# Will this change to a Trainium2 kernel pass its check?

The kernel runs 3 model parts in a row (whispd, granmoe, helium) on the 8 cores of one Trainium2 chip. It is written with Tile and Bass and kept as a source tree under src/, which a build step joins into one file. The check builds it, runs it in the instruction-level simulator with the race detector on, and compares the outputs with a reference. The source before the change passes.

## The change

~~~diff
--- a/src/granmoe/experts.py
+++ b/src/granmoe/experts.py
@@ -14,6 +14,7 @@
     seen = {(w, block(e, w, slot)) for w in ("wg", "wu") for slot in order[: order.index(slots[0])]}
     for slot in slots:
         if e == 0:
+            wait(k, k.pe, ("cache.copied", 1), ("cache.copied_dve", 2))
             tokens.ready(k, k.pe, slot)
         for w, bank, done, used in (("wg", 4, "moe.g", "moe.silu"), ("wu", 6, "moe.u", "moe.hid")):
             if slot == order[0] and e >= 2:
--- a/src/granmoe/loads.py
+++ b/src/granmoe/loads.py
@@ -19,5 +19,6 @@
         rows, step = k.ins["granmoe_w_down"][e].rearrange("(p c) n -> p c n", c=4), 1 if (e, "wd") in TRICKLE else 4
         for c in range(0, 4, step):
             out.append(Load(f"wd{e}.{c}", getattr(k.t, f"wd{e}")[:, c : c + step, :], rows[:, c : c + step, :], (), step == 1))
-    return out
+    early = next(i for i, load in enumerate(out) if load.name.startswith("wg2"))
+    return out[:early], out[early:]
 
--- a/src/helium/attend.py
+++ b/src/helium/attend.py
@@ -8,24 +8,24 @@
 from src.helium.qkv import sparse
 def scores(k):
     t = k.t
-    wait(k, k.pe, ("hel.dve", 4), ("hel.act", 5))
+    wait(k, k.pe, ("hel.dve", 5), ("hel.act", 5))
     out = k.ps[2][0:PAIRS, 0:KEYS]
     chain(k.pe, out, [(t.q_sparse[:, PAIRS * b : PAIRS * b + PAIRS], t.keys_t[:, b, 0:KEYS]) for b in range(B)], opens=True).then_inc(k.sem("hel.pe"), 1)
 def soft(k):
     t, d, out = k.t, k.sem("hel.dve"), k.ps[2][0:PAIRS, 0:KEYS]
     wait(k, k.dve, ("hel.pe", 7))
     softmax.negated_max(k.dve, t.hel_max[:], out).then_inc(d, 1)
-    wait(k, k.act, ("hel.dve", 5))
+    wait(k, k.act, ("hel.dve", 6))
     k.act.activation(out=t.weights[:], in_=out, func=FN.Exp, bias=t.hel_max[:, 0:1], accum_out=t.hel_sum[:]).then_inc(k.sem("hel.act"), 1)
     wait(k, k.dve, ("hel.act", 6))
     k.dve.reciprocal(out=t.hel_sum[:], in_=t.hel_sum[:]).then_inc(d, 1)
-    k.dve.wait_ge(d, 6)
+    k.dve.wait_ge(d, 7)
     k.dve.tensor_scalar(out=t.shares[:], in0=t.weights[:], scalar1=t.hel_sum[:, 0:1], scalar2=None, op0=MUL).then_inc(d, 1)
-    k.dve.wait_ge(d, 7)
+    k.dve.wait_ge(d, 8)
     k.dve.tensor_scalar(out=t.newest[:], in0=t.batch[:], scalar1=t.weights[:, E : E + 1], scalar2=t.hel_sum[:, 0:1], op0=MUL, op1=MUL).then_inc(d, 1)
 def turned(k):
     t = k.t
-    wait(k, k.pe, ("hel.dve", 8), ("hel.act", 3))
+    wait(k, k.pe, ("hel.dve", 9), ("hel.act", 3))
     turn(k.pe, [(k.pb[3][:, 0:PAIRS], t.shares[:, 0:E]), (k.pb[3][0:B, PAIRS : 2 * PAIRS], t.newest[:])], t.ident).then_inc(k.sem("hel.pe"), 1)
     wait(k, k.dve, ("hel.pe", 8))
     k.dve.tensor_copy(out=sparse(t.p_sparse), in_=k.pb[3][:, 0:PAIRS].rearrange("s (g b) -> s b g", g=2)[:, 0:B, :]).then_inc(k.sem("hel.dve"), 1)
@@ -33,17 +33,17 @@
 def mix(k, index):
     t = k.t
     need(k, k.pe, index, "v_cache")
-    wait(k, k.pe, ("hel.dve", 10))
+    wait(k, k.pe, ("hel.dve", 11))
     out = k.ps[4][0:PAIRS, 0:E]
     pairs = [(t.p_sparse[:, PAIRS * b : PAIRS * b + PAIRS], t.v_cache[:, b, :]) for b in range(B)]
     chain(k.pe, out, pairs + [(t.newest_t[:], t.qkv[:, 3 * E : 4 * E])], opens=True).then_inc(k.sem("hel.pe"), 1)
     wait(k, k.dve, ("hel.pe", 9))
     for g in range(2):
         k.dve.tensor_copy(out=t.mix_h[:, E * g : E * g + E], in_=out[32 * g : 32 * g + B, :]).then_inc(k.sem("hel.dve"), 1)
-    wait(k, k.pe, ("hel.dve", 12))
+    wait(k, k.pe, ("hel.dve", 13))
     turn(k.pe, [(k.pb[5][0:16, B * j : B * j + B], t.mix_h[:, j:256:16]) for j in range(16)], t.ident).then_inc(k.sem("hel.pe"), 1)
     wait(k, k.dve, ("hel.pe", 10))
     k.dve.tensor_copy(out=t.mix_ht[:], in_=k.pb[5][0:16, 0 : 16 * B]).then_inc(k.sem("hel.dve"), 1)
-    wait(k, k.pool, ("hel.dve", 13))
+    wait(k, k.pool, ("hel.dve", 14))
     exchange.gather(k, "mix_h", t.mix_hall[:].rearrange("p j b -> p (j b)"), t.mix_ht[:], "R e c -> S (R e) c")
 
--- a/src/helium/cache.py
+++ b/src/helium/cache.py
@@ -26,7 +26,7 @@
         dve.scalar_tensor_tensor(out=t.turn_all[:, out], in0=t.ident[:, src], scalar=t.turn_by[:, 2:3], in1=t.turned_cos[:, out], op0=MUL, op1=ADD).then_inc(d, 1)
 def keys(k, n, index):
     t, bank = k.t, k.pb[5 + n]
-    need(k, k.pe, index, "k_cache")
+    need(k, k.pe, index, f"k_cache.{n}")
     turn(k.pe, [(bank[:, E * i : E * i + E], t.k_cache[:, GROUP * n + i, :]) for i in range(GROUP)], t.ident).then_inc(k.sem("cache.turned"), 1)
     engine = k.act if n == 1 else k.dve
     wait(k, engine, ("cache.turned", n + 1), ("mlp.down", 2))
--- a/src/helium/fold.py
+++ /dev/null
@@ -1,18 +0,0 @@
-from src.common.kinds import ADD, FN, MUL
-from src.common.order import wait
-from src.common.stream import need
-from src.helium.config import CHUNKS
-def chunk(k, c, index):
-    t = k.t
-    if c == 0:
-        for h in (0, 1):
-            for n in ("q", "k", "v"):
-                for engine in (k.act, k.dve):
-                    need(k, engine, index, f"w{n}_h.{h}")
-        wait(k, k.act, ("rot.dve", 1))
-    wait(k, k.act, ("fold.dve", max(c - 1, 0)))
-    second = t.second[:, c % 2, :]
-    k.act.activation(out=second, in_=t.wqkv[:, CHUNKS + c, :], func=FN.Copy, scale=t.hel_gain[:, CHUNKS + c : CHUNKS + c + 1]).then_inc(k.sem("fold.act"), 1)
-    wait(k, k.dve, ("fold.act", c + 1), ("rot.dve", 1))
-    k.dve.scalar_tensor_tensor(out=t.wqkv[:, c, :], in0=t.wqkv[:, c, :], scalar=t.hel_gain[:, c : c + 1], in1=second, op0=MUL, op1=ADD).then_inc(k.sem("fold.dve"), 1)
-
--- a/src/helium/loads.py
+++ b/src/helium/loads.py
@@ -1,5 +1,6 @@
 from src.common.stream import Load
-READ = (("moe.turned", 2),)
+READ_OUT = (("heads.pe", 2), ("cq.pe", 1))
+READ_OUT2 = (("heads2.pe", 2),)
 def vectors(k):
     t = k.t
     rows = [(t.hel_gain_in[:].rearrange("p (h c) -> p h c", h=2), k.ins["helium_g_a"].rearrange("(h p c) -> p h c", h=2, c=8))]
@@ -7,17 +8,16 @@
         src = k.ins["helium_" + name].rearrange("o i -> i o")
         rows += [(out[odd:128:2, :], src) for odd in (0, 1)]
     return rows
+def cached_keys(k):
+    src = k.ins["helium_k_past"].rearrange("b o s e -> s (b o) e")
+    return [Load(f"k_cache.{n}", k.t.k_cache[:, 8 * n : 8 * n + 8, :], src[:, 8 * n : 8 * n + 8, :], READ_OUT + READ_OUT2, True) for n in range(3)]
 def weights(k):
-    t = k.t
-    wqkv = t.wqkv[:].rearrange("p (h c) n -> p h c n", h=2)
-    proj = lambda name: k.ins["helium_w_" + name].rearrange("(h p c) n -> p h c n", h=2, c=8)
-    cache = lambda name: k.ins[f"helium_{name}_past"].rearrange("b o s e -> s (b o) e")
-    out = []
-    for name, lo, hi in (("q", 0, 256), ("k", 256, 384), ("v", 384, 512)):
-        for h in range(2):
-            out.append(Load(f"w{name}_h.{h}", wqkv[:, h, :, lo:hi], proj(name)[:, h], READ))
-    out.append(Load("k_cache", t.k_cache[:], cache("k"), READ))
-    out.append(Load("v_cache", t.v_cache[:], cache("v"), READ))
-    out.append(Load("woh", t.woh[:], k.ins["helium_w_o"].rearrange("(p j) n -> p j n", j=16), READ))
+    t, out = k.t, []
+    for name in ("q", "k", "v"):
+        src = k.ins["helium_w_" + name].rearrange("(h p c) n -> p h c n", h=2, c=8)
+        dst = getattr(t, f"w{name}_h")[:].rearrange("p (h c) n -> p h c n", h=2)
+        out.append(Load(f"w{name}_h", dst, src, READ_OUT))
+    out.append(Load("v_cache", t.v_cache[:], k.ins["helium_v_past"].rearrange("b o s e -> s (b o) e"), READ_OUT2))
+    out.append(Load("woh", t.woh[:], k.ins["helium_w_o"].rearrange("(p j) n -> p j n", j=16), READ_OUT))
     return out
 
--- a/src/helium/output.py
+++ b/src/helium/output.py
@@ -6,7 +6,7 @@
 from src.helium.config import B
 def residual(k):
     t = k.t
-    wait(k, k.pe, ("hel.dve", 4))
+    wait(k, k.pe, ("hel.dve", 5))
     chain(k.pe, k.ps[6][0:B, 0:256], [(t.ident[0:B, 0:B], t.x2[:, ds(k.at.pe_column, 256)])], opens=True)
 def emit(k, index):
     t = k.t
@@ -15,6 +15,6 @@
     chain(k.pe, k.ps[6][0:B, 0:256], [(t.mix_hall[:, j, :], t.woh[:, j, :]) for j in range(16)]).then_inc(k.sem("hel.pe"), 1)
     wait(k, k.dve, ("hel.pe", 11))
     k.dve.tensor_copy(out=t.y_own[:], in_=k.ps[6][0:B, 0:256]).then_inc(k.sem("hel.dve"), 1)
-    wait(k, k.pool, ("hel.dve", 14))
+    wait(k, k.pool, ("hel.dve", 15))
     exchange.to_root(k, "y2", lambda rank: (t.y2[:, rank, :], t.y_own[:]))
 
--- a/src/helium/plan.py
+++ b/src/helium/plan.py
@@ -3,7 +3,9 @@
 from src.granmoe import plan as before
 from src.whispd import plan as whispd
 STREAM, _ = lay("stream", 0, [
-    ("wqkv", [128, 16, 512], BF16),
+    ("wq_h", [128, 16, 256], BF16),
+    ("wk_h", [128, 16, 128], BF16),
+    ("wv_h", [128, 16, 128], BF16),
     ("woh", [128, 16, 256], BF16),
     ("k_cache", [128, 24, 128], BF16),
     ("v_cache", [128, 24, 128], BF16),
@@ -28,7 +30,7 @@
     ("turn_all", [128, 128], BF16),
 ])
 LOW, LOW_END = lay("state", before.LOW_END, [
-    ("h_h", [128, 8, 24], BF16),
+    ("h_h", [128, 16, 24], BF16),
     ("squares", [128, 192], BF16),
     ("hel_rstd", [24, 1], F32),
     ("qkv", [24, 512], BF16),
@@ -40,7 +42,6 @@
     ("newest", [64, 24], BF16),
     ("newest_t", [24, 64], BF16),
 ])
-FAR, _ = lay("state", whispd.STATE_END, [("second", [128, 2, 512], BF16)])
 assert LOW_END <= whispd.AT["keys_c"]
-PLACES = STREAM + CONSTS + LOW + FAR
+PLACES = STREAM + CONSTS + LOW
 
--- a/src/helium/qkv.py
+++ b/src/helium/qkv.py
@@ -1,14 +1,19 @@
 from src.common.kinds import FN, MUL
 from src.common.matmul import chain
 from src.common.order import wait
+from src.common.stream import need
 from src.common.transpose import turn
 from src.helium import tokens
 from src.helium.config import B, CHUNKS, E, SCALE, STEP
-def project(k):
+def project(k, index):
     t, pe = k.t, k.pe
-    wait(k, pe, ("hel.dve", 1), ("fold.dve", CHUNKS))
-    for c in range(CHUNKS):
-        last = pe.matmul(k.ps[4][0:B, :], lhsT=t.h_h[:, c, :], rhs=t.wqkv[:, c, :], start=c == 0, stop=c == CHUNKS - 1, skip_group_check=True)
+    parts = ((t.wq_h, 0, 256), (t.wk_h, 256, 384), (t.wv_h, 384, 512))
+    for s in range(2 * CHUNKS):
+        wait(k, pe, ("hel.dve", s // CHUNKS + 1))
+        for n, (w, lo, hi) in enumerate(parts):
+            if s == 0:
+                need(k, pe, index, ("wq_h", "wk_h", "wv_h")[n])
+            last = pe.matmul(k.ps[4][0:B, lo:hi], lhsT=t.h_h[:, s, :], rhs=w[:, s, :], start=s == 0 and n == 0, stop=s == 2 * CHUNKS - 1, skip_group_check=True)
     last.then_inc(k.sem("hel.pe"), 1)
     tokens.factor(k)
     wait(k, k.dve, ("hel.pe", 2), ("hel.act", 3))
@@ -17,11 +22,11 @@
     return tensor[:].rearrange("p (b x) -> p b x", x=STEP)[:, :, 0:33:32]
 def rotate(k):
     t, pe = k.t, k.pe
-    wait(k, pe, ("hel.dve", 2), ("cache.copied_dve", 2), ("cache.copied", 1))
+    wait(k, pe, ("hel.dve", 3), ("cache.copied_dve", 2), ("cache.copied", 1))
     turn(pe, [(k.pb[5][:, B * i : B * i + B], t.qkv[:, E * i : E * i + E]) for i in range(3)], t.ident).then_inc(k.sem("hel.pe"), 1)
     wait(k, k.dve, ("hel.pe", 4))
     k.dve.tensor_copy(out=t.qk_t[:], in_=k.pb[5][:, 0 : 3 * B]).then_inc(k.sem("hel.dve"), 1)
-    wait(k, pe, ("hel.dve", 3), ("rot.dve", 8))
+    wait(k, pe, ("hel.dve", 4), ("rot.dve", 8))
     chain(pe, k.ps[6][:, 0:B], [(t.turn_all[:], t.qk_t[:, 0:B])], opens=True).then_inc(k.sem("hel.pe"), 1)
     chain(pe, k.ps[7][:, 0 : 2 * B], [(t.turn_all[:], t.qk_t[:, B : 3 * B])], opens=True).then_inc(k.sem("hel.pe"), 1)
     wait(k, k.dve, ("hel.pe", 5), ("cache.zero", 2))
--- a/src/helium/tokens.py
+++ b/src/helium/tokens.py
@@ -1,5 +1,5 @@
 from src.common import exchange
-from src.common.kinds import FN
+from src.common.kinds import FN, MUL
 from src.common.matmul import chain
 from src.common.order import wait
 from src.common.transpose import turn
@@ -9,8 +9,13 @@
     exchange.landed(k, k.pe, "x2")
     turn(k.pe, [(k.pb[2][:, B * c : B * c + B], t.x2[:, c:1024:CHUNKS]) for c in range(CHUNKS)], t.ident).then_inc(k.sem("hel.pe"), 1)
     wait(k, k.dve, ("hel.pe", 1))
-    k.dve.tensor_copy(out=t.h_h[:], in_=k.pb[2][:, 0 : CHUNKS * B].rearrange("p (c b) -> p c b", c=CHUNKS)).then_inc(k.sem("hel.dve"), 1)
-    wait(k, k.act, ("hel.dve", 1))
+    x = k.pb[2][:, 0 : CHUNKS * B].rearrange("p (c b) -> p c b", c=CHUNKS)
+    wait(k, k.dve, ("rot.dve", 1))
+    for h in range(2):
+        some = slice(CHUNKS * h, CHUNKS * h + CHUNKS)
+        gain = t.hel_gain[:, some].rearrange("p (c o) -> p c o", o=1).broadcast_to([128, CHUNKS, B])
+        k.dve.tensor_tensor(out=t.h_h[:, some, :], in0=x, in1=gain, op=MUL).then_inc(k.sem("hel.dve"), 1)
+    wait(k, k.act, ("hel.dve", 2))
     k.act.activation(out=t.squares[:], in_=k.pb[2][:, 0 : CHUNKS * B], func=FN.Square).then_inc(k.sem("hel.act"), 1)
 def factor(k):
     t = k.t
--- a/src/schedule.py
+++ b/src/schedule.py
@@ -3,13 +3,14 @@
 from src.granmoe import combine, experts
 from src.granmoe import loads as granmoe_loads
 from src.granmoe import tokens as granmoe_tokens
-from src.helium import attend, cache, fold, output
+from src.helium import attend, cache, output
 from src.helium import loads as helium_loads
 from src.helium import qkv as helium_qkv
 from src.helium import tokens as helium_tokens
 from src.whispd import biases, cross_attn, cross_kv, cross_q, handover, loads, mlp, norms, out_proj, qkv, self_attn
 def emit(k):
-    every = loads.weights(k) + granmoe_loads.weights(k) + helium_loads.weights(k)
+    early, late = granmoe_loads.weights(k)
+    every = loads.weights(k) + early + helium_loads.cached_keys(k) + late + helium_loads.weights(k)
     index = {load.name: i for i, load in enumerate(every)}
     enter(k, every)
     whispd(k, index)
@@ -88,7 +89,9 @@
     cache.rotation(k)
     cache.zeros(k)
     exchange.blank_elsewhere(k, k.t.y0_rest, k.t.y1, k.t.y2)
-    warm.spin(k, 60, bank=4)
+    for n in range(3):
+        cache.keys(k, n, index)
+    warm.spin(k, 16, bank=4)
     granmoe_tokens.turned(k)
     granmoe_tokens.factor(k)
     tables.silu(k)
@@ -97,19 +100,13 @@
     combine.part(k)
 def helium(k, index):
     tables.logs(k)
-    warm.spin(k, 20, bank=3)
+    warm.spin(k, 36, bank=3)
     combine.scatter_helium(k)
-    for n in range(3):
-        cache.keys(k, n, index)
-    for c in range(4):
-        fold.chunk(k, c, index)
     combine.gather_helium(k)
-    for c in range(4, 8):
-        fold.chunk(k, c, index)
-    warm.spin(k, 20, bank=4)
+    warm.spin(k, 36, bank=4)
     helium_tokens.emit(k)
     combine.scattered(k)
-    helium_qkv.project(k)
+    helium_qkv.project(k, index)
     helium_qkv.rotate(k)
     attend.scores(k)
     attend.soft(k)
--- a/src/whispd/loads.py
+++ b/src/whispd/loads.py
@@ -21,7 +21,7 @@
     w, src, n = getattr(k.t, dst), k.ins["whispd_" + name].rearrange("(p c) n -> p c n", c=6), 6 // pieces
     return [Load(f"{dst}.{i}", w[:, n * i : n * i + n, :], src[:, n * i : n * i + n, :], after if i == 0 else (), trickle) for i in range(pieces)]
 def weights(k):
-    mem = k.ins["whispd_mem"].rearrange("(i p) d -> p i d", p=128)
+    mem = k.ins["whispd_mem"].rearrange("(p i) d -> p i d", p=128)
     down = k.ins["whispd_w_down"].rearrange("(m p) n -> p m n", p=128)
     mem = [Load(f"mem.{a}", k.t.mem[:, a:b, :], mem[:, a:b, :]) for a, b in ((0, 1), (1, 3), (3, 6))]
     heads = (("heads", 32), ("heads.left", 32))
~~~

## Review

The change moves cache.keys from helium into the part before granmoe_tokens.turned and adds a PE wait in src/granmoe/experts.py. This look at src/schedule.py asks in which program order the engines meet the warm spins and the calls ahead of the point where the change places cache.keys.

~~~text
$ cat -n src/schedule.py | sed -n '10,89p'
10	from src.whispd import biases, cross_attn, cross_kv, cross_q, handover, loads, mlp, norms, out_proj, qkv, self_attn
11	def emit(k):
12	    every = loads.weights(k) + granmoe_loads.weights(k) + helium_loads.weights(k)
13	    index = {load.name: i for i, load in enumerate(every)}
14	    enter(k, every)
15	    whispd(k, index)
16	    granmoe(k, index)
17	    helium(k, index)
18	    settle(k)
19	def enter(k, every):
20	    vectors.fetch(k, k.sp, "kv", loads.group(k, "kv"))
21	    stream.issue(k, every)
22	    tables.logs(k)
23	    k.locate()
24	    consts.emit(k)
25	    exchange.meet(k)
26	    for name in ("gain", "qkv", "cross", "mlp"):
27	        vectors.fetch(k, k.pool, name, loads.group(k, name))
28	    vectors.fetch(k, k.pool, "granmoe", granmoe_loads.vectors(k))
29	    vectors.fetch(k, k.pool, "helium", helium_loads.vectors(k))
30	def whispd(k, index):
31	    t = k.t
32	    k.pe.wait_ge(k.sem("consts.pool"), 1)
33	    warm.spin(k, 40)
34	    wait(k, k.pe, ("vec.kv", 32), ("consts.dve", 2))
35	    norms.statistics(k, index)
36	    biases.emit(k, 0)
37	    norms.normalize(k)
38	    cross_kv.turned(k, 0, index)
39	    cross_kv.lifted(k, 0)
40	    for i in range(cross_kv.OWN):
41	        if i + 1 < cross_kv.OWN:
42	            cross_kv.turned(k, i + 1, index)
43	            cross_kv.lifted(k, i + 1)
44	        cross_kv.products(k, i, index)
45	        cross_kv.copies(k, i)
46	        if i == 2:
47	            norms.turn_in(k)
48	        if i == 4:
49	            wait(k, k.pe, ("vec.qkv", 48), ("ln_a.hi", 3))
50	            qkv.seed(k)
51	            biases.emit(k, 1)
52	        if i in (3, 5):
53	            cross_kv.piece(k, i // 4)
54	    qkv.emit(k, index)
55	    self_attn.scores(k)
56	    warm.spin(k, 6)
57	    self_attn.maxima(k)
58	    self_attn.shift(k)
59	    warm.spin(k, 8)
60	    self_attn.mix(k)
61	    warm.spin(k, 8)
62	    self_attn.turned(k)
63	    out_proj.gather(k, "heads", t.mix_t, t.mix_all, ("self.dve", 5))
64	    out_proj.seed_x(k, index)
65	    norms.other_gains(k)
66	    cross_q.seed(k)
67	    warm.spin(k, 24)
68	    out_proj.project(k, "heads", index, "wo", 2, t.mix_all)
69	    norms.before_cross(k, meanwhile=lambda: warm.spin(k, 30))
70	    cross_q.emit(k, index)
71	    out_proj.seed_bias(k)
72	    cross_attn.emit(k)
73	    cross_attn.finish(k)
74	    out_proj.gather(k, "heads2", t.mix_t2, t.mix_all2, ("cross.mix_t", 1))
75	    mlp.seed(k)
76	    warm.spin(k, 30, bank=3)
77	    consts.emit_folds(k)
78	    out_proj.project(k, "heads2", index, "wco", 6, t.mix_all2)
79	    norms.before_mlp(k, meanwhile=lambda: warm.spin(k, 30, bank=3))
80	    tables.gelu(k)
81	    mlp.up(k, index)
82	    mlp.quarter(k)
83	    tables.logs(k)
84	    mlp.down(k, index)
85	    handover.emit(k)
86	def granmoe(k, index):
87	    granmoe_tokens.gain(k)
88	    cache.rotation(k)
89	    cache.zeros(k)
~~~

In src/schedule.py line 87 to 89 cache.rotation and cache.zeros precede the point where the change places cache.keys, with tables.silu and the experts after it. This look at src/granmoe/experts.py, a hunk of the change, asks which banks and semaphores the expert products use and who else waits there.

~~~text
$ cat -n src/granmoe/experts.py | sed -n '1,75p'
1	from src.common import exchange
2	from src.common.kinds import FN, MUL
3	from src.common.matmul import chain
4	from src.common.order import wait
5	from src.common.stream import need
6	from src.common.transpose import turn
7	from src.granmoe import tokens
8	from src.granmoe.config import EXPERTS
9	from src.granmoe.loads import TRICKLE
10	def block(e, matrix, slot):
11	    return slot // 2 * 2 if (e, matrix) in TRICKLE else (0, 0, 2, 2, 2, 2, 6, 6)[slot]
12	def products(k, e, slots, index):
13	    t, ring, order = k.t, e % 2, tokens.ORDER
14	    seen = {(w, block(e, w, slot)) for w in ("wg", "wu") for slot in order[: order.index(slots[0])]}
15	    for slot in slots:
16	        if e == 0:
17	            tokens.ready(k, k.pe, slot)
18	        for w, bank, done, used in (("wg", 4, "moe.g", "moe.silu"), ("wu", 6, "moe.u", "moe.hid")):
19	            if slot == order[0] and e >= 2:
20	                wait(k, k.pe, (used, e - 1))
21	            if (w, block(e, w, slot)) not in seen:
22	                need(k, k.pe, index, f"{w}{e}.{block(e, w, slot)}")
23	                seen.add((w, block(e, w, slot)))
24	            last = k.pe.matmul(k.ps[bank + ring][:, :], lhsT=t.h_m[:, slot, :], rhs=getattr(t, f"{w}{e}")[:, slot, :], start=slot == order[0], stop=slot == order[-1], skip_group_check=True)
25	            if slot == order[-1]:
26	                last.then_inc(k.sem(done), 1)
27	def hidden(k, e):
28	    t, ring = k.t, e % 2
29	    wait(k, k.act, ("moe.g", e + 1), ("moe.hid", max(e - 1, 0)), ("moe.rs", 2))
30	    k.act.activation(out=t.silu[:, ring, :], in_=k.ps[4 + ring][:, :], func=FN.Silu, scale=t.moe_rstd[:, 0:1]).then_inc(k.sem("moe.silu"), 1)
31	    wait(k, k.dve, ("moe.u", e + 1), ("moe.silu", e + 1), ("moe.t", max(e - 1, 0)), ("moe.gated", 1))
32	    k.dve.scalar_tensor_tensor(out=t.hidden[:, ring, :], in0=k.ps[6 + ring][:, :], scalar=t.gated[:, e : e + 1], in1=t.silu[:, ring, :], op0=MUL, op1=MUL).then_inc(k.sem("moe.hid"), 1)
33	def turned(k, e):
34	    t, ring = k.t, e % 2
35	    wait(k, k.pe, ("moe.hid", e + 1), ("moe.hid_t", max(e - 1, 0)))
36	    turn(k.pe, [(k.pb[2 + ring][:, 128 * c : 128 * c + 128], t.hidden[:, ring, c:512:4]) for c in range(4)], t.ident).then_inc(k.sem("moe.t"), 1)
37	    wait(k, k.dve, ("moe.t", e + 1))
38	    if e == 0:
39	        exchange.left(k, k.dve, ("slices", 32), ("heads", 32), ("heads2", 32))
40	    k.dve.tensor_copy(out=t.hidden_t[:, ring], in_=k.pb[2 + ring][:, 0:512].rearrange("f (c t) -> f c t", c=4)).then_inc(k.sem("moe.hid_t"), 1)
41	def down(k, e, index):
42	    t = k.t
43	    for c in range(4) if (e, "wd") in TRICKLE else (0,):
44	        need(k, k.pe, index, f"wd{e}.{c}")
45	    wait(k, k.pe, ("moe.hid_t", e + 1))
46	    for n in (0, 1):
47	        last = chain(k.pe, k.ps[n][:, :], [(t.hidden_t[:, e % 2, c, :], getattr(t, f"wd{e}")[:, c, 512 * n : 512 * n + 512]) for c in range(4)], opens=e == 0)
48	        if e == EXPERTS - 1:
49	            last.then_inc(k.sem("moe.y"), 1)
50	def emit(k, index):
51	    order = tokens.ORDER
52	    products(k, 0, order, index)
53	    hidden(k, 0)
54	    for e in range(1, EXPERTS):
55	        products(k, e, order[:5], index)
56	        turned(k, e - 1)
57	        products(k, e, order[5:], index)
58	        hidden(k, e)
59	        down(k, e - 1, index)
60	    turned(k, EXPERTS - 1)
61	    down(k, EXPERTS - 1, index)
~~~

In src/granmoe/experts.py lines 18 to 24 experts 0 and 1 open banks 4, 5, 6 and 7; line 31 and line 37 put the DVE behind expert results. This look at src/helium/cache.py asks which banks, engines and waits cache.keys, rotation and zeros use.

~~~text
$ cat -n src/helium/cache.py | sed -n '1,50p'
1	from src.common.kinds import ADD, FREE, MUL
2	from src.common.order import wait
3	from src.common.stream import need
4	from src.common.transpose import turn
5	from src.helium.config import E
6	GROUP = 8
7	def zeros(k):
8	    wait(k, k.pool, ("mlp.down", 2))
9	    for i, tensor in enumerate((k.t.q_sparse, k.t.p_sparse)):
10	        wait(k, k.pool, ("cache.zero", i))
11	        k.pool.memset(tensor[:], 0.0).then_inc(k.sem("cache.zero"), 1)
12	def rotation(k):
13	    t, dve, d = k.t, k.dve, k.sem("rot.dve")
14	    even, odd = slice(0, 127, 2), slice(1, 128, 2)
15	    wait(k, dve, ("vec.helium", 80))
16	    dve.tensor_copy(out=t.hel_gain[:], in_=t.hel_gain_in[:]).then_inc(d, 1)
17	    dve.tensor_reduce(out=t.turn_by[:, 0:1], in_=t.ident[:, even], axis=FREE, op=ADD).then_inc(d, 1)
18	    dve.tensor_copy(out=t.turn_by[:, 3:4], in_=t.cos_in[:]).then_inc(d, 1)
19	    dve.wait_ge(d, 3)
20	    dve.tensor_scalar(out=t.turn_by[:, 1:2], in0=t.turn_by[:, 0:1], scalar1=2.0, scalar2=-1.0, op0=MUL, op1=ADD).then_inc(d, 1)
21	    dve.wait_ge(d, 4)
22	    dve.tensor_tensor(out=t.turn_by[:, 2:3], in0=t.turn_by[:, 1:2], in1=t.sin_in[:], op=MUL).then_inc(d, 1)
23	    dve.tensor_scalar(out=t.turned_cos[:], in0=t.ident[:], scalar1=t.turn_by[:, 3:4], scalar2=None, op0=MUL).then_inc(d, 1)
24	    dve.wait_ge(d, 6)
25	    for out, src in ((even, odd), (odd, even)):
26	        dve.scalar_tensor_tensor(out=t.turn_all[:, out], in0=t.ident[:, src], scalar=t.turn_by[:, 2:3], in1=t.turned_cos[:, out], op0=MUL, op1=ADD).then_inc(d, 1)
27	def keys(k, n, index):
28	    t, bank = k.t, k.pb[5 + n]
29	    need(k, k.pe, index, "k_cache")
30	    turn(k.pe, [(bank[:, E * i : E * i + E], t.k_cache[:, GROUP * n + i, :]) for i in range(GROUP)], t.ident).then_inc(k.sem("cache.turned"), 1)
31	    engine = k.act if n == 1 else k.dve
32	    wait(k, engine, ("cache.turned", n + 1), ("mlp.down", 2))
33	    copy = engine.copy if n == 1 else engine.tensor_copy
34	    copy(out=t.keys_t[:, GROUP * n : GROUP * n + GROUP, 0:E], in_=bank[:, :].rearrange("e (b s) -> e b s", b=GROUP)).then_inc(k.sem("cache.copied" if n == 1 else "cache.copied_dve"), 1)
~~~

In src/helium/cache.py lines 28 to 34 cache.keys writes banks 5, 6 and 7 on PE behind the load alone, and ACT or DVE copy into keys_t behind cache.turned and mlp.down. Open: do k_cache, keys_t, the weight tiles or the larger h_h share bytes with tiles still live? This look at src/helium/plan.py asks where they are placed.

~~~text
$ cat -n src/helium/plan.py | sed -n '1,50p'
1	from src.common.arena import lay
2	from src.common.kinds import BF16, F32
3	from src.granmoe import plan as before
4	from src.whispd import plan as whispd
5	STREAM, _ = lay("stream", 0, [
6	    ("wqkv", [128, 16, 512], BF16),
7	    ("woh", [128, 16, 256], BF16),
8	    ("k_cache", [128, 24, 128], BF16),
9	    ("v_cache", [128, 24, 128], BF16),
10	    ("keys_t", [128, 24, 130], BF16),
11	    ("q_sparse", [128, 1560], BF16),
12	    ("p_sparse", [128, 1560], BF16),
13	    ("x2_in", [24, 1024], BF16),
14	    ("x2", [24, 1024], BF16),
15	    ("mix_h", [24, 256], BF16),
16	    ("mix_ht", [16, 384], BF16),
17	    ("mix_hall", [128, 16, 24], BF16),
18	    ("y_own", [24, 256], BF16),
19	    ("y2", [24, 8, 256], BF16),
20	])
21	CONSTS, _ = lay("consts", before.CONSTS_END, [
22	    ("hel_gain_in", [128, 16], BF16),
23	    ("hel_gain", [128, 16], F32),
24	    ("cos_in", [128, 1], BF16),
25	    ("sin_in", [128, 1], BF16),
26	    ("turn_by", [128, 4], F32),
27	    ("turned_cos", [128, 128], BF16),
28	    ("turn_all", [128, 128], BF16),
29	])
30	LOW, LOW_END = lay("state", before.LOW_END, [
31	    ("h_h", [128, 8, 24], BF16),
32	    ("squares", [128, 192], BF16),
33	    ("hel_rstd", [24, 1], F32),
34	    ("qkv", [24, 512], BF16),
35	    ("qk_t", [128, 72], BF16),
36	    ("hel_max", [64, 1], F32),
37	    ("hel_sum", [64, 1], F32),
38	    ("weights", [64, 129], F32),
39	    ("shares", [64, 129], BF16),
40	    ("newest", [64, 24], BF16),
41	    ("newest_t", [24, 64], BF16),
42	])
43	FAR, _ = lay("state", whispd.STATE_END, [("second", [128, 2, 512], BF16)])
44	assert LOW_END <= whispd.AT["keys_c"]
45	PLACES = STREAM + CONSTS + LOW + FAR
~~~

src/helium/plan.py lines 5 to 10 put k_cache at byte 24576 and keys_t behind it in stream, and line 44 asserts LOW_END against keys_c, while the change grows h_h by 384 bytes. Which tiles of src/granmoe/plan.py share those bytes, and where does before.LOW_END lie?

~~~text
$ grep -rnE 'lay\(|^    \("|_END|^AT|assert|PLACES|def |for .* in|\("[a-z]' src/granmoe/plan.py
4:EXPERTS, _ = lay("experts", 0, [(f"{n}{e}", [128, 4, 1024] if n == "wd" else [128, 8, 512], BF16) for e in range(4) for n in ("wg", "wu", "wd")])
5:CONSTS, CONSTS_END = lay("consts", before.CONSTS_END, [
6:    ("moe_gain_in", [128, 8], BF16),
7:    ("moe_gain", [128, 8], F32),
8:    ("gates", [128, 4], BF16),
9:    ("gated", [128, 4], F32),
10:    ("moe_squares", [128, 2], F32),
11:    ("moe_sum", [128, 1], F32),
12:    ("moe_rstd", [128, 1], F32),
14:LOW, LOW_END = lay("state", 0, [
15:    ("h_m", [128, 8, 128], BF16),
16:    ("eighth", [128, 1024], BF16),
17:    ("silu", [128, 2, 512], F32),
18:    ("hidden", [128, 2, 512], BF16),
19:    ("scratch", [128, 768], BF16),
21:assert LOW_END <= before.AT["keys_c"]
22:HIGH, HIGH_END = lay("state", before.AT["keys_c"], [
23:    ("hidden_t", [128, 2, 4, 128], BF16),
24:    ("part_m", [128, 1024], BF16),
25:    ("y1_own", [16, 1024], BF16),
27:assert HIGH_END <= before.AT["keys_c"] + 7680
28:FAR, FAR_END = lay("state", before.AT["values_c"], [
29:    ("y1_in", [128, 1024], BF16),
30:    ("y1", [128, 1024], BF16),
31:    ("x2_own", [3, 1024], BF16),
33:assert FAR_END <= before.AT["mem_t"] + 1536
34:PLACES = EXPERTS + CONSTS + LOW + HIGH + FAR
~~~

The stream and state bytes of src/helium/plan.py lines 5 to 10 and 30 to 42 are also laid out by the plan imported on line 4. Which tiles does src/whispd/plan.py place there, and in which order?

~~~text
$ grep -rnE . src/whispd/plan.py
1:from src.common import plan as shared
2:from src.common.arena import lay
3:from src.common.kinds import BF16, F32
4:STREAM, _ = lay("stream", 0, [
5:    ("wq", [128, 6, 192], BF16),
6:    ("wk", [128, 6, 192], BF16),
7:    ("wv", [128, 6, 192], BF16),
8:    ("mem", [128, 6, 768], BF16),
9:    ("wck", [128, 6, 192], BF16),
10:    ("wcv", [128, 6, 192], BF16),
11:    ("wo", [128, 6, 768], BF16),
12:    ("wcq", [128, 6, 192], BF16),
13:    ("wco", [128, 6, 768], BF16),
14:    ("wup", [128, 6, 768], BF16),
15:    ("wdown", [128, 6, 768], BF16),
16:])
17:CONSTS, CONSTS_END = lay("consts", shared.END, [
18:    ("rows", [1, 4224], BF16),
19:    ("gains_in", [128, 36], BF16),
20:    ("gains", [128, 36], F32),
21:    ("k_bias", [128, 2, 3], F32),
22:    ("v_bias", [128, 2, 192], BF16),
23:])
24:STATE, STATE_END = lay("state", 0, [
25:    ("x", [96, 2, 768], BF16),
26:    ("xn", [96, 2, 768], BF16),
27:    ("h_t", [128, 6, 192], BF16),
28:    ("ln_stats", [96, 2, 2, 6], F32),
29:    ("ln_mean", [96, 2, 2], F32),
30:    ("ln_rstd", [96, 2], F32),
31:    ("ln_shift", [96, 1], F32),
32:    ("neg", [96, 3], BF16),
33:    ("neg9", [96, 9], F32),
34:    ("inverse", [96, 3], F32),
35:    ("queries", [65, 3, 96], BF16),
36:    ("keys", [65, 3, 192], BF16),
37:    ("values", [96, 2, 3, 65], BF16),
38:    ("probs", [96, 2, 288], BF16),
39:    ("mixed", [96, 192], BF16),
40:    ("mix_t", [32, 576], BF16),
(62 lines in all)
~~~

The terms of src/whispd/plan.py lines 5 to 15 put wo at 20736 to 29952 and wcq to 32256, so k_cache (24576 to 30720) overlies wo and wcq; src/granmoe/plan.py keeps the experts apart. keys_c itself was not shown. Where do lines 41 to 62 put it, and which tiles lie ahead of it?

~~~text
$ cat -n src/whispd/plan.py | sed -n '40,62p'
40	    ("mix_t", [32, 576], BF16),
41	    ("mix_all", [128, 6, 96], BF16),
42	    ("queries_c", [65, 3, 96], BF16),
43	    ("keys_c", [65, 12, 3, 128], BF16),
44	    ("values_c", [128, 12, 3, 65], BF16),
45	    ("mem_t", [128, 2, 6, 128], BF16),
46	    ("mix_t2", [32, 576], BF16),
47	    ("mix_all2", [128, 6, 96], BF16),
48	    ("slices", [96, 768], BF16),
49	    ("y0", [128, 768], BF16),
50	])
51	AT = {name: at for name, _, _, _, at in STATE}
52	OVER_X, _ = lay("state", AT["x"], [("probs_c", [128, 3, 12, 96], BF16)])
53	OVER_PROBS, _ = lay("state", AT["x"], [("quarter_x", [96, 768], F32)])
54	OVER_KEYS, _ = lay("state", AT["keys_c"], [
55	    ("hid_t", [128, 6, 96], BF16),
56	    ("part", [96, 768], BF16),
57	])
58	OWN, OVER_END = lay("state", AT["keys_c"] + 7680, [("own", [24, 768], BF16)])
59	AT |= {name: at for name, _, _, _, at in OVER_KEYS}
60	assert OVER_END <= AT["values_c"]
61	OVER_MEM, _ = lay("state", AT["mem_t"] + 1536, [("y0_rest", [64, 768], BF16)])
62	PLACES = STREAM + CONSTS + STATE + OWN + OVER_MEM + OVER_X + OVER_PROBS + OVER_KEYS
~~~

src/whispd/plan.py lines 36 to 43 place values, probs, mixed, mix_t, mix_all and queries_c ahead of keys_c; the start of keys_c depends on how lay rounds offsets. How does src/common/arena.py, imported in src/helium/plan.py line 1, round them, and does it tie overlapping tiles to waits?

~~~text
$ cat -n src/common/arena.py | sed -n '1,60p'
1	import math
2	from types import SimpleNamespace
3	from concourse import mybir
4	from src.common.kinds import BF16, F32, width
5	FIRST, END = 16512, 229344
6	REGIONS = {}
7	_at = 0
8	for _name, _size in (("stream", 61440), ("experts", 98304), ("consts", 12800), ("state", 40288)):
9	    REGIONS[_name] = (_at, _size)
10	    _at += _size
11	assert FIRST + _at <= END, FIRST + _at
12	def lay(region, start, rows):
13	    out, at = [], start
14	    for name, shape, dtype in rows:
15	        size = math.prod(shape[1:]) * width(dtype)
16	        out.append((name, shape, dtype, region, at))
17	        at += -(-size // 32) * 32
18	    assert at <= REGIONS[region][1], (region, start, at)
19	    return out, at
20	def place(nc, placings):
21	    t = SimpleNamespace()
22	    for name, shape, dtype, region, at in placings:
23	        tensor = nc.alloc_sbuf_tensor_at(name, list(shape), dtype, offset=FIRST + REGIONS[region][0] + at)
24	        setattr(t, name, tensor)
25	    return t
26	def banks(psum):
27	    wide = psum[:, :].bitcast(BF16)
28	    f32 = [psum[:, 512 * b : 512 * (b + 1)] for b in range(8)]
29	    b16 = [wide[:, 1024 * b : 1024 * (b + 1)] for b in range(8)]
30	    return f32, b16
31	def slab(nc):
32	    return (
33	        nc.sbuf_tensor("slab", [128, END - FIRST], mybir.dt.uint8),
34	        nc.psum_tensor("banks", [128, 8 * 512], F32),
35	    )
~~~

src/common/arena.py lines 12 to 17 round tiles to 32 bytes and order nothing; lines 26 to 30 make pb and ps two views of the same banks. cache.keys therefore fills banks 5 to 7. Who in src/whispd used those banks last, and does cross attention treat the memory rows, now (p i), apart by chunk?

~~~text
$ grep -rnE 'k\.(ps|pb)\[|t\.mem\b|keys_c|values_c|probs_c|"mlp\.' src/whispd
src/whispd/cross_attn.py:13:    bank = k.ps[2 + r % RING]
src/whispd/cross_attn.py:21:    chain(k.pe, bank[0:ROWS, :].rearrange("q (i r) -> q i r", i=4), [(t.queries_c[0:E, h, :], t.keys_c[0:E, 4 * j : 4 * j + 4, h, :])], opens=True).then_inc(k.sem("cross.s"), 1)
src/whispd/cross_attn.py:30:    src = k.ps[4][E : E + 1, h * 96 : h * 96 + 96]
src/whispd/cross_attn.py:34:    k.act.copy(out=k.t.queries_c[E : E + 1, h, :], in_=k.ps[4][E : E + 1, h * 96 : h * 96 + 96]).then_inc(k.sem("cross.row"), 1)
src/whispd/cross_attn.py:37:    bank = k.ps[SHIFTED[u % 2]]
src/whispd/cross_attn.py:41:        last = k.pe.matmul(bank[:, i * 96 : i * 96 + 96], lhsT=t.keys_c[:, 4 * j + i, h, :], rhs=t.queries_c[:, h, :], start=i == 0, stop=True, skip_group_check=True)
src/whispd/cross_attn.py:44:    out = t.probs_c[:, h, 4 * j : 4 * j + 4, :]
src/whispd/cross_attn.py:51:        last = chain(k.pe, k.ps[6][0:ROWS, h * WIDE : h * WIDE + WIDE], [(t.probs_c[:, h, i, :], t.values_c[:, i, h, :])], opens=h == 0 and i == 0)
src/whispd/cross_attn.py:82:    mixed = k.ps[6][0:ROWS, 0 : HEADS * WIDE].rearrange("q (h e) -> q h e", h=HEADS)
src/whispd/cross_attn.py:85:    turn(k.pe, [(k.pb[2][0:32, j * 96 : j * 96 + 96], t.mixed[:, j:192:6]) for j in range(6)], t.ident).then_inc(k.sem("cross.turned"), 1)
src/whispd/cross_attn.py:87:    k.dve.tensor_copy(out=t.mix_t2[:], in_=k.pb[2][0:32, 0:576]).then_inc(k.sem("cross.mix_t"), 1)
src/whispd/cross_q.py:9:    for i, (out, cols) in enumerate(pair_and_third(k.ps[4], 96)):
src/whispd/cross_q.py:12:    t, ps = k.t, k.ps[4]
src/whispd/cross_kv.py:16:    turn(k.pe, [(k.pb[7][:, c * 128 : c * 128 + 128], t.mem[:, i, c:768:6]) for c in range(6)], t.ident).then_inc(k.sem("kv.turned"), 1)
src/whispd/cross_kv.py:20:    k.act.copy(out=t.mem_t[:, i % 2], in_=k.pb[7][:, 0:768].rearrange("p (c r) -> p c r", c=6)).then_inc(k.sem("kv.mem_t"), 1)
src/whispd/cross_kv.py:22:    t, ps, mem_t = k.t, k.ps[5 + i % 2], k.t.mem_t[:, i % 2]
src/whispd/cross_kv.py:32:    t, ps, out = k.t, k.ps[5 + i % 2], k.sem("kv.out")
src/whispd/cross_kv.py:34:    biases.keys_out(k, t.keys_c[0:E, i], ps, 0, 128, out)
src/whispd/cross_kv.py:36:    k.dve.tensor_tensor(out=t.values_c[:, i, :, 0:E], in0=by_head(ps[:, 256:448]), in1=by_head(t.v_bias[:, 0, :]), op=ADD).then_inc(out, 1)
src/whispd/cross_kv.py:42:        (flat(t.keys_c[0:E, OWN + lo : OWN + hi]), flat(t.keys_c[0:E, lo:hi])),
src/whispd/cross_kv.py:43:        (flat(t.values_c[:, OWN + lo : OWN + hi]), flat(t.values_c[:, lo:hi])),
src/whispd/handover.py:18:    wait(k, k.pool, ("mlp.part", 2))
src/whispd/handover.py:24:        chain(k.pe, k.ps[2 + bank][0:OWN, 0 : hi - lo], [(t.fold24[:], t.slices[:, lo:hi])], opens=True).then_inc(k.sem("hand.pe"), 1)
src/whispd/handover.py:26:    k.act.copy(out=t.own[:, 0:512], in_=k.ps[2][0:OWN, :]).then_inc(k.sem("hand.act"), 1)
src/whispd/handover.py:28:    k.dve.tensor_copy(out=t.own[:, 512:768], in_=k.ps[3][0:OWN, 0:256]).then_inc(k.sem("hand.dve"), 1)
src/whispd/mlp.py:14:        row(k.pe, k.ps[6 + bank][0:ROWS, 0 : hi - lo], t.quarter[0:1, 0:96], t.rows[0:1, B_DOWN + lo : B_DOWN + hi], opens=True)
src/whispd/mlp.py:16:    return k.ps[4 + m // 3][:, m % 3 * 96 : m % 3 * 96 + 96]
src/whispd/mlp.py:27:            last.then_inc(k.sem("mlp.up"), 1)
src/whispd/mlp.py:30:        wait(k, k.act, ("mlp.up", i + 1))
src/whispd/mlp.py:31:        k.act.activation(out=t.hid_t[:, 3 * i : 3 * i + 3, :], in_=k.ps[4 + i][:, 0:288].rearrange("f (m q) -> f m q", m=3), func=FN.Gelu_apprx_tanh).then_inc(k.sem("mlp.act"), 1)
src/whispd/mlp.py:35:        k.act.mul(k.t.quarter_x[:, lo:hi], k.ps[bank][0:ROWS, 0 : hi - lo], 0.25).then_inc(k.sem("mlp.quarter"), 1)
src/whispd/mlp.py:42:            wait(k, k.pe, ("mlp.act", m // 3 + 1))
src/whispd/mlp.py:43:            last = chain(k.pe, k.ps[6 + bank][0:ROWS, 0 : hi - lo], [(t.hid_t[:, m, :], t.wdown[:, m, lo:hi])])
src/whispd/mlp.py:44:        last.then_inc(k.sem("mlp.down"), 1)
src/whispd/mlp.py:46:        wait(k, k.dve, ("mlp.down", bank + 1), ("mlp.quarter", bank + 1))
src/whispd/mlp.py:47:        k.dve.tensor_tensor(out=t.part[:, lo:hi], in0=k.ps[6 + bank][0:ROWS, 0 : hi - lo], in1=t.quarter_x[:, lo:hi], op=ADD).then_inc(k.sem("mlp.part"), 1)
src/whispd/biases.py:6:    t, bank, ones = k.t, k.ps[(5, 3)[n]], k.t.ones
src/whispd/plan.py:43:    ("keys_c", [65, 12, 3, 128], BF16),
src/whispd/plan.py:44:    ("values_c", [128, 12, 3, 65], BF16),
src/whispd/plan.py:52:OVER_X, _ = lay("state", AT["x"], [("probs_c", [128, 3, 12, 96], BF16)])
(51 lines in all)
~~~

Line 41 and line 51 of src/whispd/cross_attn.py run all 96 query columns over chunk after chunk, so (p i) only permutes keys and values alike; line 51 also opens one range for a whole bank, as project now does. Bank 5 is read by ACT at mlp.py line 31, which PE waits for at line 42; banks 6 and 7 are read by DVE at line 47. Does PE in src/whispd/handover.py wait for that?

~~~text
$ cat -n src/whispd/handover.py | sed -n '1,50p'
1	from src.common import exchange, warm
2	from src.common.matmul import chain
3	from src.common.order import wait
4	from src.whispd.out_proj import HALVES
5	OWN, READ = 24, 128
6	READERS = (0, 1, 2, 3, 4, 5)
7	OTHERS = (5, 6, 7)
8	def _rows(rank, lo, hi):
9	    first = OWN * rank
10	    return max(first, lo), min(first + OWN, hi)
11	def _cut(k, dst, lo, hi):
12	    def of_rank(rank):
13	        a, b = _rows(rank, lo, hi)
14	        return (dst[a - lo : b - lo], k.t.own[a - OWN * rank : b - OWN * rank]) if a < b else None
15	    return of_rank
16	def emit(k):
17	    t = k.t
18	    wait(k, k.pool, ("mlp.part", 2))
19	    exchange.within_half(k, "slices", lambda g, member: (t.slices[OWN * g : OWN * g + OWN], t.part[OWN * member : OWN * member + OWN]))
20	    warm.spin(k, 24, bank=4)
21	    exchange.landed(k, k.pe, "slices", 32)
22	    wait(k, k.pe, ("consts.dve", 7))
23	    for bank, lo, hi in HALVES:
24	        chain(k.pe, k.ps[2 + bank][0:OWN, 0 : hi - lo], [(t.fold24[:], t.slices[:, lo:hi])], opens=True).then_inc(k.sem("hand.pe"), 1)
25	    wait(k, k.act, ("hand.pe", 1))
26	    k.act.copy(out=t.own[:, 0:512], in_=k.ps[2][0:OWN, :]).then_inc(k.sem("hand.act"), 1)
27	    wait(k, k.dve, ("hand.pe", 2))
28	    k.dve.tensor_copy(out=t.own[:, 512:768], in_=k.ps[3][0:OWN, 0:256]).then_inc(k.sem("hand.dve"), 1)
29	    wait(k, k.pool, ("hand.act", 1), ("hand.dve", 1))
30	    exchange.to_all(k, "y0", _cut(k, t.y0, 0, READ))
31	    exchange.to_root(k, "y0_rest", _cut(k, t.y0_rest, READ, 192))
~~~

In src/whispd/handover.py line 24 PE reads all slices rows after landed, and line 19 with line 18 sends them, own slot included, after mlp.part 2, so banks 6 and 7 are free by then. Open: on which queue do the three k_cache loads sit, what waits precede them, and what does need count? This look takes src/common/stream.py, imported by the changed loads.

~~~text
$ cat -n src/common/stream.py | sed -n '1,75p'
1	RING, TRICKLE = 8, 3
2	class Load:
3	    def __init__(self, name, dst, src, after=(), trickle=False):
4	        self.name, self.dst, self.src, self.after, self.trickle = name, dst, src, after, trickle
5	def slot(k, i):
6	    return k.sem(f"stream.{i % RING}")
7	def complete(k, engine, i):
8	    engine.wait_ge(slot(k, i), 16 * (i // RING + 1))
9	def issue(k, loads):
10	    for i, load in enumerate(loads):
11	        for name, count in load.after:
12	            k.sp.wait_ge(k.sem(name), count)
13	        ahead = i - (TRICKLE if load.trickle else RING)
14	        if ahead >= 0:
15	            complete(k, k.sp, ahead)
16	        if load.trickle and i >= RING:
17	            complete(k, k.sp, i - RING)
18	        k.sp.dma_start(out=load.dst, in_=load.src).then_inc(slot(k, i), 16)
19	def need(k, engine, index, name):
20	    complete(k, engine, index[name])
~~~

src/common/stream.py lines 10 to 18 issue every load on SP, one load in flight per slot, so need counts exactly and SP stops for READ_OUT and READ_OUT2 before wg2. Who raises heads.pe, heads2.pe and cq.pe, and which banks do the lines that raise or name granmoe token semaphores use?

~~~text
$ grep -rnE '(heads2?|cq|\})\.pe"|moe\.(turned|rs|h|ss|sq|pe|x)[a-z_]*"|moe\.turned|k\.p[sb]\[[^]]*\].*(moe|h_m)|(h_m|moe_).*k\.p[sb]\[|wcq|"wc?o"' src
src/schedule.py:68:    out_proj.project(k, "heads", index, "wo", 2, t.mix_all)
src/schedule.py:78:    out_proj.project(k, "heads2", index, "wco", 6, t.mix_all2)
src/whispd/cross_q.py:13:    need(k, k.pe, index, "wcq.0")
src/whispd/cross_q.py:18:            last = chain(k.pe, out, [(t.wcq[:, c, cols], t.h_t[:, c, 0:96])])
src/whispd/cross_q.py:19:    last.then_inc(k.sem("cq.pe"), 1)
src/whispd/cross_q.py:20:    k.act.wait_ge(k.sem("cq.pe"), 1)
src/whispd/plan.py:11:    ("wo", [128, 6, 768], BF16),
src/whispd/plan.py:12:    ("wcq", [128, 6, 192], BF16),
src/whispd/plan.py:13:    ("wco", [128, 6, 768], BF16),
src/whispd/loads.py:37:        *_rows(k, "wo", "w_o", 2),
src/whispd/loads.py:38:        *_rows(k, "wcq", "w_cq"),
src/whispd/loads.py:39:        *_rows(k, "wco", "w_co", 6, trickle=True),
src/granmoe/tokens.py:9:    name, done = ("moe.lo", LO) if slot in LO else ("moe.hi", HI)
src/granmoe/tokens.py:22:        turn(k.pe, blocks, t.ident).then_inc(k.sem("moe.turned"), 1)
src/granmoe/tokens.py:23:    wait(k, k.dve, ("moe.turned", 1), ("moe.gain", 1))
src/granmoe/tokens.py:27:    wait(k, k.act, ("moe.turned", 2), ("moe.gain", 1))
src/granmoe/tokens.py:30:        k.act.activation(out=t.h_m[:, slot, :], in_=src, func=FN.Copy, scale=t.moe_gain[:, slot : slot + 1]).then_inc(k.sem("moe.hi"), 1)
src/granmoe/tokens.py:33:    k.act.activation(out=t.scratch[:], in_=t.y0[:], func=FN.Square, accum_out=t.moe_squares[:, 0:1]).then_inc(k.sem("moe.sq"), 1)
src/granmoe/tokens.py:36:    wait(k, k.dve, ("moe.sq", 1), ("moe.st", 1))
src/granmoe/tokens.py:39:    k.act.activation(out=t.moe_rstd[:], in_=t.moe_sum[:], func=FN.Ln, scale=1.0 / D, bias=EPS).then_inc(k.sem("moe.rs"), 1)
src/granmoe/tokens.py:40:    wait(k, k.act, ("moe.rs", 1))
src/granmoe/tokens.py:41:    k.act.activation(out=t.moe_rstd[:], in_=t.moe_rstd[:], func=FN.Exp, scale=-0.5).then_inc(k.sem("moe.rs"), 1)
src/granmoe/tokens.py:42:    wait(k, k.dve, ("moe.rs", 2))
src/granmoe/experts.py:18:        for w, bank, done, used in (("wg", 4, "moe.g", "moe.silu"), ("wu", 6, "moe.u", "moe.hid")):
src/granmoe/experts.py:24:            last = k.pe.matmul(k.ps[bank + ring][:, :], lhsT=t.h_m[:, slot, :], rhs=getattr(t, f"{w}{e}")[:, slot, :], start=slot == order[0], stop=slot == order[-1], skip_group_check=True)
src/granmoe/experts.py:29:    wait(k, k.act, ("moe.g", e + 1), ("moe.hid", max(e - 1, 0)), ("moe.rs", 2))
src/granmoe/experts.py:30:    k.act.activation(out=t.silu[:, ring, :], in_=k.ps[4 + ring][:, :], func=FN.Silu, scale=t.moe_rstd[:, 0:1]).then_inc(k.sem("moe.silu"), 1)
src/granmoe/experts.py:32:    k.dve.scalar_tensor_tensor(out=t.hidden[:, ring, :], in0=k.ps[6 + ring][:, :], scalar=t.gated[:, e : e + 1], in1=t.silu[:, ring, :], op0=MUL, op1=MUL).then_inc(k.sem("moe.hid"), 1)
src/granmoe/experts.py:35:    wait(k, k.pe, ("moe.hid", e + 1), ("moe.hid_t", max(e - 1, 0)))
src/granmoe/experts.py:36:    turn(k.pe, [(k.pb[2 + ring][:, 128 * c : 128 * c + 128], t.hidden[:, ring, c:512:4]) for c in range(4)], t.ident).then_inc(k.sem("moe.t"), 1)
src/granmoe/experts.py:40:    k.dve.tensor_copy(out=t.hidden_t[:, ring], in_=k.pb[2 + ring][:, 0:512].rearrange("f (c t) -> f c t", c=4)).then_inc(k.sem("moe.hid_t"), 1)
src/granmoe/experts.py:45:    wait(k, k.pe, ("moe.hid_t", e + 1))
src/granmoe/combine.py:11:        k.dve.scalar_tensor_tensor(out=t.part_m[:, cols], in0=k.ps[n][:, :], scalar=FACTOR, in1=t.eighth[:, cols], op0=MUL, op1=ADD).then_inc(k.sem("moe.part"), 1)
src/helium/loads.py:2:READ = (("moe.turned", 2),)
~~~

Line 19 of src/whispd/cross_q.py raises cq.pe after the last wcq product; the lines showed no raiser of heads.pe or heads2.pe, nor the bank of the granmoe_tokens transposes at src/granmoe/tokens.py line 22. Both stay open and are weighed so in the verdict. Does the changed kernel pass with these two points unread?

## Verdict

1. The change turns k_cache before the experts, starts helium loads earlier, drops the fold, multiplies the gain into a doubled h_h, and loads mem as (p i).
2. Weightiest risk: cache.keys fills banks 5 to 7 (cache.py 28 to 34), and experts 0 and 1 open 4 to 7 (experts.py 18 to 24). The new PE wait for cache.copied 1 and cache.copied_dve 2 covers all three copies before expert 0.
3. Earlier readers: bank 5 is released by mlp.py 42. DVE reads banks 6 and 7 at mlp.py 47; handover.py 18 to 24 puts PE behind mlp.part 2 through slices.
4. Stream bytes: k_cache (24576 to 30720) overlies wo and wcq; v_cache overlies wcq and wco. SP waits for READ_OUT and READ_OUT2 stand before those loads. The raisers of heads.pe and heads2.pe were not read: open, likely raised by the projections.
5. Queue: stream.py 10 to 18 keeps one load per slot; the whispd loads stand ahead of the new waits, so no cycle appears.
6. State: h_h grows by 384 bytes; LOW_END 15232 stays below keys_c 15712. squares now reaches mix_t, whose sending experts.py 39 awaits.
7. The (p i) order permutes keys and values alike (cross_attn.py 41, 51). One opening range per bank is also used at line 51.
8. Open: the bank at tokens.py 22, likely not 5 to 7.

Forecast: passes.

## The check

~~~text
tile_stack_whispd_granmoe_helium.py: 45 modules, 1501 lines
Relative error of output 0 in the simulator: 4.667e-03
Relative error of output 1 in the simulator: 5.050e-03
Relative error of output 2 in the simulator: 5.989e-03
1 passed
~~~

## What the pass rests on

The changed kernel passed, which does not show that the wait on cache.copied and cache.copied_dve in src/granmoe/experts.py carries the load; the bank at src/granmoe/tokens.py line 22 stayed unread. Which bank is it, which engine fills h_m for the first slot of ORDER, and would tokens.ready alone cover the copies out of banks 5 to 7?

~~~text
$ cat -n src/granmoe/tokens.py | sed -n '1,50p'
1	from src.common import exchange
2	from src.common.kinds import ADD, FN, MUL
3	from src.common.order import wait
4	from src.common.transpose import turn
5	from src.granmoe.config import CHUNKS, D, EPS
6	LO, HI = (0, 6, 1, 7, 2), (3, 4, 5)
7	ORDER = (0, 3, 6, 1, 4, 7, 5, 2)
8	def ready(k, engine, slot):
9	    name, done = ("moe.lo", LO) if slot in LO else ("moe.hi", HI)
10	    wait(k, engine, (name, done.index(slot) + 1))
11	def gain(k):
12	    wait(k, k.dve, ("vec.granmoe", 64))
13	    k.dve.tensor_copy(out=k.t.moe_gain[:], in_=k.t.moe_gain_in[:]).then_inc(k.sem("moe.gain"), 1)
14	def turned(k):
15	    t = k.t
16	    exchange.landed(k, k.pe, "y0", 48)
17	    wait(k, k.pe, ("hand.act", 1), ("hand.dve", 1))
18	    for part in (0, 1):
19	        blocks = []
20	        for i, (_, first, step) in enumerate(CHUNKS[3 * part : 3 * part + 3]):
21	            blocks.append((k.pb[2 + part][:, 128 * i : 128 * i + 128], t.y0[:, first : first + 127 * step + 1 : step]))
22	        turn(k.pe, blocks, t.ident).then_inc(k.sem("moe.turned"), 1)
23	    wait(k, k.dve, ("moe.turned", 1), ("moe.gain", 1))
24	    for slot in LO:
25	        src = k.pb[2][:, 128 * (slot % 6) : 128 * (slot % 6) + 128]
26	        k.dve.tensor_scalar(out=t.h_m[:, slot, :], in0=src, scalar1=t.moe_gain[:, slot : slot + 1], scalar2=None, op0=MUL).then_inc(k.sem("moe.lo"), 1)
27	    wait(k, k.act, ("moe.turned", 2), ("moe.gain", 1))
28	    for slot in HI:
29	        src = k.pb[3][:, 128 * (slot - 3) : 128 * (slot - 3) + 128]
30	        k.act.activation(out=t.h_m[:, slot, :], in_=src, func=FN.Copy, scale=t.moe_gain[:, slot : slot + 1]).then_inc(k.sem("moe.hi"), 1)
31	def factor(k):
32	    t = k.t
33	    k.act.activation(out=t.scratch[:], in_=t.y0[:], func=FN.Square, accum_out=t.moe_squares[:, 0:1]).then_inc(k.sem("moe.sq"), 1)
34	    twice = t.y0[:, 0:256]
35	    k.dve.scalar_tensor_tensor(out=t.hidden[:, 0, 0:256], in0=twice, scalar=1.0, in1=twice, op0=MUL, op1=MUL, accum_out=t.moe_squares[:, 1:2]).then_inc(k.sem("moe.st"), 1)
36	    wait(k, k.dve, ("moe.sq", 1), ("moe.st", 1))
37	    k.dve.tensor_tensor(out=t.moe_sum[:], in0=t.moe_squares[:, 0:1], in1=t.moe_squares[:, 1:2], op=ADD).then_inc(k.sem("moe.st"), 1)
38	    wait(k, k.act, ("moe.st", 2))
39	    k.act.activation(out=t.moe_rstd[:], in_=t.moe_sum[:], func=FN.Ln, scale=1.0 / D, bias=EPS).then_inc(k.sem("moe.rs"), 1)
40	    wait(k, k.act, ("moe.rs", 1))
41	    k.act.activation(out=t.moe_rstd[:], in_=t.moe_rstd[:], func=FN.Exp, scale=-0.5).then_inc(k.sem("moe.rs"), 1)
42	    wait(k, k.dve, ("moe.rs", 2))
43	    k.dve.tensor_scalar(out=t.gated[:], in0=t.gates[:], scalar1=t.moe_rstd[:, 0:1], scalar2=None, op0=MUL).then_inc(k.sem("moe.gated"), 1)
44	def eighth(k):
45	    t = k.t
46	    exchange.landed(k, k.pool, "y0", 48)
47	    for i, (lo, n) in enumerate(((0, 768), (768, 256))):
48	        wait(k, k.pool, ("moe.eighth", i))
49	        k.pool.tensor_scalar(out=t.eighth[:, lo : lo + n], in0=t.y0[:, 0:n], scalar1=0.125, scalar2=None, op0=MUL).then_inc(k.sem("moe.eighth"), 1)
~~~

src/granmoe/tokens.py uses banks 2 and 3, which closes that point; slot 0 leads ORDER and waits for moe.lo from DVE, so tokens.ready says nothing of the ACT copy out of bank 6. Which files in lib/concourse define RaceCondition, and do their lines name PSUM?

~~~text
$ grep -rnE 'RaceCondition|race_detect|[Rr]ace.*(PSUM|psum)|(PSUM|psum).*[Rr]ace' lib/concourse
(library or docs, not printed)
~~~

The grep pointed to lib/concourse/race_detector.pyi, where lines 41 to 53 name RaceCondition, SemaphoreRace and a PSUM bank conflict apart. What do the lines around 30 to 109 say about PSUM accesses by two engines?

~~~text
$ cat -n lib/concourse/race_detector.pyi | sed -n '30,109p'
(library or docs, not printed)
~~~

The stub has a race class for unordered accesses by two engines to the same PSUM bank in the same 32-partition quadrant, whether they read or write; the lines looked at settle nothing about timing. In src/granmoe/tokens.py slot 0 leads ORDER and is filled by DVE, so with cache.copied gone nothing read puts PE behind the ACT copy of bank 6. Does the check report that as a race?

The PE wait for cache.copied 1 in products keeps expert 0 from opening bank 6 for wu0 while ACT still copies the second group of turned keys out of it into keys_t. tokens.ready for slot 0 covers DVE alone through moe.lo, whose copies of banks 5 and 7 stand earlier on DVE. Without the ACT part of the wait, the matmul of slot 0 into bank 6 is unordered with that copy, and the race detector should stop the run with a data race.

~~~diff
--- a/src/granmoe/experts.py
+++ b/src/granmoe/experts.py
@@ -14,7 +14,7 @@
     seen = {(w, block(e, w, slot)) for w in ("wg", "wu") for slot in order[: order.index(slots[0])]}
     for slot in slots:
         if e == 0:
-            wait(k, k.pe, ("cache.copied", 1), ("cache.copied_dve", 2))
+            wait(k, k.pe, ("cache.copied_dve", 2))
             tokens.ready(k, k.pe, slot)
         for w, bank, done, used in (("wg", 4, "moe.g", "moe.silu"), ("wu", 6, "moe.u", "moe.hid")):
             if slot == order[0] and e >= 2:
~~~

Data race likely: the race detector should stop the run with RaceCondition or its PSUM bank conflict form, naming PSUM bank 6, the PE matmul of wu0 slot 0 at experts.py products and the ACT copy in cache.keys.

~~~text
tile_stack_whispd_granmoe_helium.py: 45 modules, 1501 lines
E   concourse.bass_interp.WorkerRaceCondition: Worker process crashed during simulation: 1 (exit code 1), 2 (exit code 1), 3 (exit code 1), 5 (exit code 1), 6 (exit code 1), 7 (exit code 1), 8 (exit code 1)
E   Worker 1 raised bass_rust.PsumBankConflict: PSUM bank conflict (core 0): PE WRITE(banks) and the earlier Activation READ(banks) both use PSUM bank 6, partitions 0-31, and nothing orders them: the earlier instruction is Activation instruction #50 and engine PE is only synchronized with Activation instructions through #49. Two engines may not access one 2048-byte PSUM bank within the same 32-partition quadrant at the same time, reads included and whether or not their bytes overlap (here partitions 0-127 on Activation and 0-127 on PE): the bank is one single-ported RAM per partition and the hardware does not arbitrate. On trn2 the NEFF runs to completion and NRT reports TRAINIUM_NC_ERROR_TYPE_PSUM_COLLISION (NRT_EXEC_COMPLETED_WITH_ERR, code 1004), a colliding read can return corrupted data and a colliding Activation or DVE write is mostly dropped; measured for every pairing of a PE write, an Activation read or write and a DVE read or write in one block, clean across quadrants and across banks. Order the two with a semaphore wait, or put them on different banks. (neuron-cc's schedul
E   Prior Instruction I-21111 : ACT TensorCopy wait:S[mlp.down]>=2 out=[dt.bfloat16@timed_kernel/keys_t_187_set+1040:[[3120, 128], [130, 8], [1, 128]]] in=[dt.bfloat16@banks_set+6144:[[8192, 128], [1, 1024]]]  update:S[cache.copied]++1 layer=timed_kernel
E   Current Instruction I-21183 :  PE Matmult wait:S[stream.5]>=64 out=[dt.float32@banks_set+3072:[[4096, 128], [1, 512]]] in=[dt.bfloat16@timed_kernel/wu0_152_set:[[4096, 128], [1, 512]], dt.bfloat16@timed_kernel/h_m_170_set:[[1024, 128], [1, 128]]] start_tensor_calc=True stop_tensor_calc=False tile_size=(128, 128) tile_position=(0, 0)  layer=timed_kernel
E   Prior READ AP: PhysicalAccessPattern(ap=[[8192, 128], [1, 1024]], offset=6144, dtype=dt.bfloat16, dynamic_ap_info=None, memref='banks', memsetref='banks_set', shape_register=None, bass_ap=None)
E   Current WRITE AP: PhysicalAccessPattern(ap=[[4096, 128], [1, 512]], offset=3072, dtype=dt.float32, dynamic_ap_info=None, memref='banks', memsetref='banks_set', shape_register=None, bass_ap=None)
E   Prior Instruction Traceback:
E     File "test_sim_stack_whispd_granmoe_helium.py", line 1161, in test_tile_stack_whispd_granmoe_helium
E       _rtest()
E     File "test_sim_stack_whispd_granmoe_helium.py", line 867, in test_tile_stack_whispd_granmoe_helium
E       _ret = tile_stack_whispd_granmoe_helium_kernel(tc, ins, outs)
E     File "src/main.py:19, in tile_stack_whispd_granmoe_helium_kernel
E       schedule__emit(k)
E     File "src/schedule.py:17, in schedule__emit
E       schedule__granmoe(k, index)
E     File "src/schedule.py:93, in schedule__granmoe
E       helium_cache__keys(k, n, index)
E     File "src/helium/cache.py:34, in helium_cache__keys
E       copy(out=t.keys_t[:, helium_cache__GROUP * n : helium_cache__GROUP * n + helium_cache__GROUP, 0:helium_config__E], in_=bank[:, :].rearrange("e (b s) -> e b s", b=helium_cache__GROUP)).then_inc(k.sem("cache.copied" if n == 1 else "cache.copied_dve"), 1)
E   Current Instruction Traceback:
E     File "test_sim_stack_whispd_granmoe_helium.py", line 1161, in test_tile_stack_whispd_granmoe_helium
E       _rtest()
E     File "test_sim_stack_whispd_granmoe_helium.py", line 867, in test_tile_stack_whispd_granmoe_helium
E       _ret = tile_stack_whispd_granmoe_helium_kernel(tc, ins, outs)
E     File "src/main.py:19, in tile_stack_whispd_granmoe_helium_kernel
E       schedule__emit(k)
E     File "src/schedule.py:17, in schedule__emit
E       schedule__granmoe(k, index)
E     File "src/schedule.py:99, in schedule__granmoe
E       granmoe_experts__emit(k, index)
E     File "src/granmoe/experts.py:53, in granmoe_experts__emit
E       granmoe_experts__products(k, 0, order, index)
E     File "src/granmoe/experts.py:25, in granmoe_experts__products
E       last = k.pe.matmul(k.ps[bank + ring][:, :], lhsT=t.h_m[:, slot, :], rhs=getattr(t, f"{w}{e}")[:, slot, :], start=slot == order[0], stop=slot == order[-1], skip_group_check=True)
E   (The other workers' errors are in this exception's `raised`, and on stderr.)
1 failed
~~~

## Why

In the changed kernel, cache.keys turns k_cache into banks 5, 6 and 7 before the experts run, and ACT copies bank 6 into keys_t, raising cache.copied. In src/granmoe/experts.py, PE waits for cache.copied 1 before expert 0 writes bank 6 with wu0. For slot 0, tokens.ready waits for moe.lo, which DVE raises. Without the cache.copied part, the run ended in PsumBankConflict on bank 6: that copy was Activation instruction #50, and PE was synchronized with Activation through #49. The runs do not isolate the cache.copied_dve wait, the READ_OUT waits or the (p i) load.

Carry away: where ACT's copy of bank 6 came before expert 0, the run with PE waiting for cache.copied passed and the run without that part failed; the source before the change, with the copy after the experts, passed.

Read before the verdict: src/schedule.py:10-89, src/granmoe/experts.py:1-75, src/helium/cache.py:1-50, src/helium/plan.py:1-50, src/whispd/plan.py:40-62, src/common/arena.py:1-60, src/whispd/handover.py:1-50, src/common/stream.py:1-75.
